# Will this change to a Trainium2 kernel pass its check?

The kernel runs 4 model parts in a row (lintf, samvit, mingru, tinystar) on the 8 cores of one Trainium2 chip. It is written with Tile and Bass and kept as a source tree under src/, which a build step joins into one file. The check builds it, runs it in the instruction-level simulator with the race detector on, and compares the outputs with a reference. The source before the change passes.

## The change

~~~diff
--- a/src/common/exchange.py
+++ b/src/common/exchange.py
@@ -26,7 +26,11 @@
     trigger = pool.remote_dma_broadcast_einops(dst, src, remote_sem=arrived, local_sem=sent, **how)
     if last:
         trigger.wait_op(last[-1].sem, last[-1].count, "sem-ge")
-    return _track(p, arrived, trigger.ins.remote_sem_inc(), dst, sent, pool.remote_dma_broadcast_local_sem_inc, src)
+    out = _track(p, arrived, trigger.ins.remote_sem_inc(), dst, sent, pool.remote_dma_broadcast_local_sem_inc, src)
+    if name not in ("halves0", "all"):
+        for n in range(2, 17, 2):
+            pool.wait_ge(arrived, n)
+    return out
 def gather(p, name, every, mine, ready):
     return _broadcast(p, name, every, mine, ready, repeat="R p f -> S p R f")
 def scatter(p, name, out, mine, ready, pattern="R p S f -> S p R f", **sizes):
--- a/src/samvit/scores.py
+++ b/src/samvit/scores.py
@@ -42,7 +42,8 @@
                 m = (lane if last else lane.quiet).matmul(out[par * 64 : par * 64 + 64, j, :], a, t("s.prT")[:, par, j, :], start=True, stop=True)
         marks.append(m)
     inverse, view = t("s.inverse"), lambda b: p.bank[b].ap[:, 0:384].rearrange("p (j r) -> p j r", j=3)
-    m = p.bank[SUMS].free = p.dve.after(marks[0]).reciprocal(inverse, view(SUMS))
+    m = p.bank[SUMS].free = p.act.after(marks[0]).activation(inverse, view(SUMS), FN.Ln)
+    m = p.act.after(m).activation(inverse, inverse, FN.Exp, scale=-1.0)
     p.bank[MIX].free = p.dve.after(marks[1], m).tensor_tensor(t("s.mT"), view(MIX), inverse, ALU.mult)
     return p.bank[MIX].free
 
~~~

## Review

The change adds waits on the arrived semaphore to exchange.py and moves a reciprocal from p.dve to p.act in scores.py. What does _broadcast set up around the new loop, and what does _track record for the semaphores arrived and sent?

~~~text
$ cat -n src/common/exchange.py | sed -n '1,60p'
1	from concourse.libnrt import CoreAddress, get_dma_mask_from_physical, logical_to_physical_core_id
2	from concourse.replica_groups import get_cc_xor_peer_info
3	from src.common.isa import GROUP
4	from src.common.lanes import Mark
5	CORES_PER_NODE = 128
6	UPPER = 0xFF00
7	TO_FIRST = 4 * 16 + 4 * 8
8	class Sent:
9	    def __init__(self, here, there):
10	        self.here, self.there = here, there
11	def _semaphores(p, name):
12	    return [p.tc.alloc_semaphore(f"{name}_{end}", fresh=True) for end in ("in", "out")]
13	def _track(p, arrived, n, dst, sent, m, src):
14	    p.foreign += [(arrived, n, dst), (sent, m, src)]
15	    return Sent(Mark(sent, m), Mark(arrived, n))
16	def flat(marks):
17	    if isinstance(marks, (list, tuple)):
18	        return [m for part in marks for m in flat(part)]
19	    return [] if marks is None else [marks]
20	def _broadcast(p, name, dst, src, ready, **how):
21	    arrived, sent = _semaphores(p, name)
22	    pool, last = p.nc.gpsimd, flat(ready)
23	    p.pool.after(last[:-1])
24	    if not p.entered:
25	        how["bir_kernel_barrier"], p.entered = GROUP, True
26	    trigger = pool.remote_dma_broadcast_einops(dst, src, remote_sem=arrived, local_sem=sent, **how)
27	    if last:
28	        trigger.wait_op(last[-1].sem, last[-1].count, "sem-ge")
29	    return _track(p, arrived, trigger.ins.remote_sem_inc(), dst, sent, pool.remote_dma_broadcast_local_sem_inc, src)
30	def gather(p, name, every, mine, ready):
31	    return _broadcast(p, name, every, mine, ready, repeat="R p f -> S p R f")
32	def scatter(p, name, out, mine, ready, pattern="R p S f -> S p R f", **sizes):
33	    return _broadcast(p, name, out, mine, ready, rearrange=pattern, sizes=sizes or None)
34	def swap(p, *sends):
35	    ends = [_semaphores(p, name) for name, *_ in sends]
36	    pool = p.nc.gpsimd
37	    for arm in pool.switch_core_id(n=CORES_PER_NODE):
38	        peer = get_cc_xor_peer_info(arm.logical, 4)
39	        for (arrived, sent), (_, theirs, mine, ready) in zip(ends, sends):
40	            for m in flat(ready):
41	                pool.wait_ge(m.sem, m.count)
42	            pool.remote_dma(theirs, mine, remote_sem=arrived, local_sem=sent, pid=peer.peer_pid, routing_id=peer.peer_routing_id, dma_engine_mask=peer.peer_dma_mask & UPPER)
43	    n = bin(peer.peer_dma_mask & UPPER).count("1")
44	    return [_track(p, arrived, n, theirs, sent, n, mine) for (arrived, sent), (_, theirs, mine, _) in zip(ends, sends)]
45	def share(p, name, slots, mine, ready):
46	    ends = [_semaphores(p, f"{name}{k}") for k in range(2)]
47	    pool, sent = p.nc.gpsimd, ends[0][1]
48	    for arm in pool.switch_core_id(n=CORES_PER_NODE):
49	        peer, self_ = get_cc_xor_peer_info(arm.logical, 4), CoreAddress.from_physical(logical_to_physical_core_id(arm.logical))
50	        slot = 1 - arm.logical % 8 // 4
51	        for m in flat(ready):
52	            pool.wait_ge(m.sem, m.count)
53	        for pid, rid, mask in ((peer.peer_pid, peer.peer_routing_id, peer.peer_dma_mask), (self_.pnc, self_.rid, 0xFFFF & ~peer.peer_dma_mask)):
54	            pool.remote_dma(slots[slot], mine, remote_sem=ends[slot][0], local_sem=sent, pid=pid, routing_id=rid, dma_engine_mask=mask)
55	    n = bin(peer.peer_dma_mask).count("1")
56	    p.foreign += [(ends[k][0], n, slots[k]) for k in range(2)] + [(sent, 16, mine)]
57	    return [Mark(end[0], n) for end in ends], Mark(sent, 16)
58	def to_first(p, name, pieces, ready):
59	    arrived, sent = _semaphores(p, name)
60	    pool = p.nc.gpsimd
~~~

Lines 26 and 29 take the count added to arrived from trigger.ins.remote_sem_inc(), and _track stores that count with dst in p.foreign. Where are gather and scatter called, under which names, and where is p.foreign read?

~~~text
$ grep -rnE 'gather\(|scatter\(|_broadcast\(|halves0|foreign|share\(|swap\(|to_first\(' src
src/tinystar/attend.py:16:    ones = t("ident")[0:1, 0:1].to_broadcast([1, 128])
src/tinystar/attend.py:47:    d = p.dve.after(m, inv).tensor_tensor(t("t.mix"), src, t("t.inv").rearrange("p (g a) -> p g a", a=1).to_broadcast([128, 3, 64]), ALU.mult)
src/samvit/mlp.py:60:        sent.append(exchange.scatter(p, f"halves{c}", t(f"s.halves{c}"), t("s.part")[:, C.COLS[c]], m, "R (m S j) c -> S (R m j) c", m=4, j=4))
src/samvit/scores.py:17:    m = bank.free = p.dve.after(m).tensor_tensor(shifted, s, top.rearrange("p (j a) -> p j a", a=1).to_broadcast([128, 3, 128]), ALU.subtract)
src/samvit/scores.py:34:    ones, marks = t("ones").to_broadcast([128, 64]), []
src/schedule.py:52:            states = exchange.gather(p, "states", t("l.states"), t("l.mine").rearrange("p j f -> p (j f)"), mine)
src/schedule.py:66:            (heads,) = exchange.swap(p, ("heads", t("s.other"), t("s.mT").rearrange("p j r -> p (j r)"), mT))
src/schedule.py:70:            other_work = lambda: exchange.to_first(p, "y0", [(slots.by_rank(p.gathered["y0"]), own)], l_mlp.output(p, 1, rest))
src/schedule.py:78:            pieces = exchange.gather(p, "pieces", t("m.pieces"), t("m.piece").rearrange("p k r -> p (k r)"), piece)
src/schedule.py:87:            trail = exchange.scatter(p, "trail", t("m.gT"), t("m.g"), g)
src/schedule.py:97:            exchange.to_first(p, "y1y2", outs, [y1, y2])
src/schedule.py:100:            h2s = exchange.gather(p, "h2s", t("t.h2s"), t("t.h2T").rearrange("p k r -> p (k r)"), h2)
src/schedule.py:102:                p.foreign.append((h2s.here.sem, h2s.here.count, p.gathered[name]))
src/schedule.py:106:            shares = exchange.scatter(p, "shares", t("t.shares"), t("t.part"), part, "R p (S c) -> S p R c")
src/schedule.py:107:            exchange.gather(p, "all", t("t.all"), t("t.y"), t_total.stage(p, shares))
src/common/mm.py:13:    return (p.t("ident")[:n, i : i + 1].to_broadcast([n, rows]), stack[:n, cols])
src/common/mm.py:16:    return (stack[:n, cols], p.t("ident")[:n, i : i + 1].to_broadcast([n, rows]))
src/common/slots.py:8:    ("s.halves0", (128, 512), BF16),
src/common/warm.py:3:    wide = ident.rearrange("p (a n) -> p a n", a=1).to_broadcast([128, 4, 128])
src/common/thin.py:25:    ones = p.t("ones").to_broadcast([128, 128])
src/common/thin.py:29:    return x.rearrange("p (a r) -> p a r", a=1).to_broadcast([128, tiles, rows])
src/common/thin.py:32:    return columns.rearrange("p (k a) -> p k a", a=1).to_broadcast([128, tiles, rows])
src/common/exchange.py:14:    p.foreign += [(arrived, n, dst), (sent, m, src)]
src/common/exchange.py:20:def _broadcast(p, name, dst, src, ready, **how):
src/common/exchange.py:30:def gather(p, name, every, mine, ready):
src/common/exchange.py:31:    return _broadcast(p, name, every, mine, ready, repeat="R p f -> S p R f")
src/common/exchange.py:32:def scatter(p, name, out, mine, ready, pattern="R p S f -> S p R f", **sizes):
src/common/exchange.py:33:    return _broadcast(p, name, out, mine, ready, rearrange=pattern, sizes=sizes or None)
src/common/exchange.py:34:def swap(p, *sends):
src/common/exchange.py:45:def share(p, name, slots, mine, ready):
src/common/exchange.py:56:    p.foreign += [(ends[k][0], n, slots[k]) for k in range(2)] + [(sent, 16, mine)]
src/common/exchange.py:58:def to_first(p, name, pieces, ready):
src/common/exchange.py:75:        p.foreign += [(arrived, len(pieces) * TO_FIRST, gathered), (sent, len(pieces) * 16, mine(0))]
src/common/program.py:34:            self.foreign = []
src/common/program.py:37:            for sem, count, ap in self.foreign:
src/mingru/windows.py:21:        m = (lane if k == 3 else lane.quiet).matmul(out[:, k, :], t("s.halves0")[:, s], t("m.fold")[:, 0 : C.ROWS], start=True, stop=True)
src/mingru/windows.py:28:    a = chain(p, low.ap[:N, :], [(fold, t("s.halves0"))], low.free)
src/mingru/mlp.py:27:    (far,) = exchange.swap(p, ("m_h2", t("m.h2")[:, 1, :], h2T, h2))
src/mingru/mlp.py:42:    (swapped,) = exchange.swap(p, ("m_p", t("m.far"), t("m.pT").rearrange("p k r -> p (k r)"), share))
src/lintf/mix.py:42:    d = p.dve.after(d).tensor_tensor(mixed, both[:, :, :, 0:64], den.to_broadcast([128, 2, 4, 64]), ALU.mult)
(44 lines in all)
~~~

The calls are at schedule.py 52, 78, 87, 100, 106 and 107 and samvit/mlp.py 60. Open hazards: arrived never reaching 16, pool blocked before its own send, a cycle through pool, an inverse read before activation finishes, Ln of zero. Which sends follow the call at schedule.py 52?

~~~text
$ cat -n src/schedule.py | sed -n '1,80p'
1	from contextlib import ExitStack
2	from src.common import consts, exchange, norm, outputs, slots, warm
3	from src.common.isa import ALU, FN
4	from src.common.program import Program
5	from src.lintf import attend as l_attend
6	from src.lintf import loads as l_loads
7	from src.lintf import mix as l_mix
8	from src.lintf import mlp as l_mlp
9	from src.lintf import plan as l_plan
10	from src.mingru import config as m_config
11	from src.mingru import loads as m_loads
12	from src.mingru import mlp as m_mlp
13	from src.mingru import plan as m_plan
14	from src.mingru import scan as m_scan
15	from src.mingru import windows as m_windows
16	from src.samvit import attend as s_attend
17	from src.samvit import loads as s_loads
18	from src.samvit import mlp as s_mlp
19	from src.samvit import plan as s_plan
20	from src.samvit import scores as s_scores
21	from src.tinystar import attend as t_attend
22	from src.tinystar import keys as t_keys
23	from src.tinystar import loads as t_loads
24	from src.tinystar import mlp as t_mlp
25	from src.tinystar import plan as t_plan
26	from src.tinystar import query as t_query
27	from src.tinystar import total as t_total
28	PLAN = [*consts.PLAN, *slots.PLAN, *l_plan.PLAN, *s_plan.PLAN, *m_plan.PLAN, *t_plan.PLAN]
29	def fill(p, core):
30	    s_small, s_weights = s_loads.batches(p, core)
31	    m_small, gates, m_wo, m_mlp_weights = m_loads.batches(p)
32	    t_small, keys, values, t_first, t_late = t_loads.batches(p, core)
33	    for small in (s_small, m_small, t_small):
34	        p.stream.park(small)
35	    for batches in (s_weights, gates, keys, m_wo, m_mlp_weights, t_first, values, t_late):
36	        p.stream.add(batches)
37	def run(tc, ins, outs):
38	    with ExitStack() as stack, tc.manual_schedule():
39	        p = Program(tc, ins, outs, PLAN, stack)
40	        t, nc = p.t, p.nc
41	        p.stream.add(l_loads.batches(p))
42	        side = nc.vector.snap(nc.vector.partition_id() // 4)
43	        p.gathered = slots.gathered(p)
44	        with p.section("stack"):
45	            p.stream.through("l.rows2")
46	            core = nc.sync.partition_id()
47	            fill(p, core)
48	            norm.roots(p)
49	            consts.make(p)
50	            nc.gpsimd.remote_dma_hostgen_rebase()
51	            k, mine = l_attend.stage(p)
52	            states = exchange.gather(p, "states", t("l.states"), t("l.mine").rearrange("p j f -> p (j f)"), mine)
53	            s_attend.empty(p)
54	            p.stream.unpark("s.vec", "s.rows")
55	            p.stream.through("l.down1", after=states.here)
56	            parts = l_mlp.stage(p, l_mix.stage(p, k, states), lambda: s_attend.ahead(p), lambda: s_attend.prepare(p))
57	            norm.roots(p)
58	            rows, ready = l_mlp.send(p, 0, side, parts[0])
59	            p.stream.through("s.up1", after=rows.here)
60	            p.stream.through("s.down0", beside=True)
61	            late = lambda: rest.append(l_mlp.send(p, 1, side, parts[1])[1])
62	            rest = []
63	            qk, v = s_attend.stage(p, l_mlp.output(p, 0, ready), late)
64	            folds = m_windows.prepare(p)
65	            mT = s_scores.stage(p, qk, v)
66	            (heads,) = exchange.swap(p, ("heads", t("s.other"), t("s.mT").rearrange("p j r -> p (j r)"), mT))
67	            p.stream.through("m.gate", after=heads.here)
68	            s_mlp.early(p, mT)
69	            own = lambda rank: t("l.y")[:, 1 - rank // 4, :]
70	            other_work = lambda: exchange.to_first(p, "y0", [(slots.by_rank(p.gathered["y0"]), own)], l_mlp.output(p, 1, rest))
71	            halves, tails = s_mlp.stage(p, heads, other_work)
72	            p.stream.through("m.up", after=halves.here)
73	            ready = m_windows.ahead(p)
74	            doubled = t_keys.double(p)
75	            t_keys.turn(p, range(0, 5), (6, 7, 4, 5), doubled)
76	            piece = m_windows.stage(p, folds, ready, halves.there)
77	            p.act.engine.preload_act_table(FN.Silu)
78	            pieces = exchange.gather(p, "pieces", t("m.pieces"), t("m.piece").rearrange("p k r -> p (k r)"), piece)
79	            p.stream.through("t.wq0", after=pieces.here)
80	            y1 = m_windows.rows(p, tails.there)
~~~

Mark is imported from src/common/lanes.py by exchange.py line 4. How does a lane's after() turn a mark into a wait, and does a lane's own mark on itself give a wait?

~~~text
$ cat -n src/common/lanes.py | sed -n '1,80p'
1	EPOCH = [0]
2	class Mark:
3	    def __init__(self, sem, count):
4	        self.sem, self.count, self.epoch = sem, count, EPOCH[0]
5	class Quiet:
6	    def __init__(self, lane):
7	        self.lane = lane
8	    def __getattr__(self, op):
9	        return lambda *args, **how: self.lane.issue(op, False, args, how)
10	class Lane:
11	    def __init__(self, name, engine, sem):
12	        self.name, self.engine, self.sem = name, engine, sem
13	        self.quiet = Quiet(self)
14	        self.begin()
15	    def begin(self):
16	        self.count, self.covered, self.seen, self.touched = 0, True, {}, {}
17	    def after(self, *marks):
18	        for m in marks:
19	            if isinstance(m, (list, tuple)):
20	                self.after(*m)
21	            elif m is not None and m.epoch == EPOCH[0] and self.seen.get(id(m.sem), 0) < m.count:
22	                self.engine.wait_ge(m.sem, m.count)
23	                self.seen[id(m.sem)] = m.count
24	        return self
25	    def issue(self, op, marked, args, how):
26	        for a in (*args, *how.values()):
27	            tensor = getattr(a, "tensor", None)
28	            if tensor is not None and tensor.name not in self.touched:
29	                self.touched[tensor.name] = a
30	        inst = getattr(self.engine, op)(*args, **how)
31	        self.covered = marked
32	        if not marked:
33	            return None
34	        inst.then_inc(self.sem, 1)
35	        self.count += 1
36	        return Mark(self.sem, self.count)
37	    def __getattr__(self, op):
38	        return lambda *args, **how: self.issue(op, True, args, how)
~~~

The change replaces the reciprocal of scores.py line 45 by two activations. Which matmul fills the SUMS bank, which lines use inverse and the banks before it, and what does the p.act lane do ahead in this file?

~~~text
$ cat -n src/samvit/scores.py | sed -n '1,60p'
1	from src.common.isa import ALU, FN, X
2	from src.common.turn import bf16
3	from src.common.warm import spin
4	from src.samvit.attend import EVEN, ODD
5	MIX, SUMS = 7, 3
6	def scores(p, par, qk):
7	    t, lo, bank = p.t, par * 64, p.bank[(EVEN, ODD)[par]]
8	    for j in range(3):
9	        lane = p.pe.after(qk)
10	        m = (lane if j == 2 else lane.quiet).matmul(bank.ap[:, j * 128 : j * 128 + 128], t("s.qT")[lo : lo + 64, j, :], t("s.kT")[lo : lo + 64, j, :], start=False, stop=True, skip_group_check=True)
11	    return m
12	def weights(p, par, m):
13	    t, bank = p.t, p.bank[(EVEN, ODD)[par]]
14	    s = bank.ap[:, 0:384].rearrange("p (j r) -> p j r", j=3)
15	    top, shifted = t("s.top")[:, par, :], t("s.shifted")[:, par, :, :]
16	    m = p.dve.after(m).tensor_reduce(top, s, X, ALU.max)
17	    m = bank.free = p.dve.after(m).tensor_tensor(shifted, s, top.rearrange("p (j a) -> p j a", a=1).to_broadcast([128, 3, 128]), ALU.subtract)
18	    return p.act.after(m).activation(t("s.pr")[:, par, :, :], shifted, FN.Exp)
19	def turned(p, par, m):
20	    t, bank = p.t, p.bank[par]
21	    dst = bf16(bank)[:, 0:384].rearrange("p (j r) -> p j r", j=3)
22	    for j in range(3):
23	        lane = p.pe.after(m, bank.free)
24	        k = (lane if j == 2 else lane.quiet).transpose(dst[:, j, :], t("s.pr")[:, par, j, :], t("ident"))
25	    bank.free = p.dve.after(k).tensor_copy(t("s.prT")[:, par, :, :], dst) if par == 0 else p.act.after(k).copy(t("s.prT")[:, par, :, :], dst)
26	    return bank.free
27	def stage(p, qk, v):
28	    t = p.t
29	    raw = [scores(p, par, qk) for par in range(2)]
30	    spin(p, 4, 3)
31	    raised = [weights(p, par, raw[par]) for par in range(2)]
32	    ready = [turned(p, par, raised[par]) for par in range(2)]
33	    spin(p, 4, 1)
34	    ones, marks = t("ones").to_broadcast([128, 64]), []
35	    for name in (SUMS, MIX):
36	        out = p.bank[name].ap[:, 0:384].rearrange("p (j r) -> p j r", j=3)
37	        for par in range(2):
38	            for j in range(3):
39	                lane = p.pe.after(ready[par], v, p.bank[name].free)
40	                a = ones if name == SUMS else t("s.v")[:, 2 * j + par, :]
41	                last = par == 1 and j == 2
42	                m = (lane if last else lane.quiet).matmul(out[par * 64 : par * 64 + 64, j, :], a, t("s.prT")[:, par, j, :], start=True, stop=True)
43	        marks.append(m)
44	    inverse, view = t("s.inverse"), lambda b: p.bank[b].ap[:, 0:384].rearrange("p (j r) -> p j r", j=3)
45	    m = p.bank[SUMS].free = p.dve.after(marks[0]).reciprocal(inverse, view(SUMS))
46	    p.bank[MIX].free = p.dve.after(marks[1], m).tensor_tensor(t("s.mT"), view(MIX), inverse, ALU.mult)
47	    return p.bank[MIX].free
~~~

Line 46 orders DVE after both PE and the new Exp mark, and lanes.py line 22 waits on a lane's own semaphore, so the three-step chain Ln, Exp, multiply is ordered. scores.py line 44 names s.inverse, whose type and place were not shown there. Which lines of src place s.inverse and s.mT, and where else do they appear?

~~~text
$ grep -rnE 's\.inverse|FN\.Ln|"s\.mT"|SUMS|preload_act_table|FN =|nc\.gpsimd|p\.pool|\.pool\.' src
src/tinystar/query.py:9:    t, pool = p.t, p.pool
src/tinystar/query.py:18:    pool, t = p.pool.after(free), p.t
src/tinystar/mlp.py:17:    p.act.engine.preload_act_table(FN.Gelu_apprx_tanh)
src/samvit/mlp.py:18:        steps += [(t("s.mT")[:, k, :], t("s.own")[:, k, cols], mT) for k in range(3)]
src/samvit/mlp.py:42:    p.act.engine.preload_act_table(FN.Gelu_apprx_tanh)
src/samvit/plan.py:24:        ("s.mT", (128, 3, 128), BF16),
src/samvit/plan.py:37:        ("s.inverse", (128, 3, 128), F32),
src/samvit/scores.py:5:MIX, SUMS = 7, 3
src/samvit/scores.py:35:    for name in (SUMS, MIX):
src/samvit/scores.py:40:                a = ones if name == SUMS else t("s.v")[:, 2 * j + par, :]
src/samvit/scores.py:44:    inverse, view = t("s.inverse"), lambda b: p.bank[b].ap[:, 0:384].rearrange("p (j r) -> p j r", j=3)
src/samvit/scores.py:45:    m = p.bank[SUMS].free = p.dve.after(marks[0]).reciprocal(inverse, view(SUMS))
src/samvit/scores.py:46:    p.bank[MIX].free = p.dve.after(marks[1], m).tensor_tensor(t("s.mT"), view(MIX), inverse, ALU.mult)
src/samvit/attend.py:11:    m = p.pool.memset(p.t("l.x1z")[:, 1, :], 0.0)
src/samvit/attend.py:12:    m = p.pool.after(m).memset(p.t("s.hank")[32:64, :, :], 0.0)
src/samvit/attend.py:13:    p.empty = p.pool.after(m).memset(p.t("s.hank")[64:128, :, :], 0.0)
src/schedule.py:50:            nc.gpsimd.remote_dma_hostgen_rebase()
src/schedule.py:66:            (heads,) = exchange.swap(p, ("heads", t("s.other"), t("s.mT").rearrange("p j r -> p (j r)"), mT))
src/schedule.py:77:            p.act.engine.preload_act_table(FN.Silu)
src/common/isa.py:5:FN = mybir.ActivationFunctionType
src/common/norm.py:4:    p.act.engine.preload_act_table_set("natural_log_exp_and_others")
src/common/norm.py:7:    m = p.act.after(ready, p.eps_ready).activation(root, total, FN.Ln, bias=p.t("eps")[: root.shape[0], column : column + 1], scale=scale)
src/common/consts.py:15:    pool, ident, flip = p.pool, p.t("ident"), p.t("flip")
src/common/exchange.py:22:    pool, last = p.nc.gpsimd, flat(ready)
src/common/exchange.py:23:    p.pool.after(last[:-1])
src/common/exchange.py:36:    pool = p.nc.gpsimd
src/common/exchange.py:47:    pool, sent = p.nc.gpsimd, ends[0][1]
src/common/exchange.py:60:    pool = p.nc.gpsimd
src/common/program.py:14:        engines = dict(pe=nc.tensor, act=nc.scalar, dve=nc.vector, pool=nc.gpsimd)
src/mingru/windows.py:9:    p.pool.after(p.empty).tensor_tensor(t("m.fold"), ident[:, 0:64], ident[:, 64:128], ALU.add)
src/mingru/windows.py:10:    p.pool.tensor_copy(t("m.order")[:, 0 : C.CRIT], ident[:N, C.REST : C.ROWS])
src/mingru/windows.py:11:    return p.pool.tensor_copy(t("m.order")[:, C.CRIT : C.ROWS], ident[:N, 0 : C.REST])
src/mingru/windows.py:15:    return p.pool.after(m).tensor_scalar(cols[:, C.SHIFTED : C.SHIFTED + 1], cols[:, C.BIAS_F : C.BIAS_F + 1], C.SHIFT, 0.5, ALU.add, ALU.mult)
src/mingru/mlp.py:26:    p.act.engine.preload_act_table(FN.Silu)
src/mingru/scan.py:13:    b = p.pool.after(a).tensor_scalar(feed, th, -0.5, 0.5, ALU.mult, ALU.add)
src/lintf/mlp.py:16:    p.act.engine.preload_act_table(FN.Gelu_apprx_tanh)
src/lintf/attend.py:27:    ones = p.pool.memset(t("l.v")[:, :, 64:65], 1.0)
~~~

A wait at 2, 4, ... below the full count may be met by different senders; the docs may hold the full rule for waits below the last increment. Where do docs describe a semaphore race or waits met by more than one increment?

~~~text
$ grep -rnE 'SemaphoreRace|race detector|which increment|several increments|any subset|intermediate (value|count)' docs
(library or docs, not printed)
~~~

Names that start with halves other than halves0 take the new waits; mlp.py line 60 makes one send for each c. What stands between the pieces it sends?

~~~text
$ cat -n src/samvit/mlp.py | sed -n '25,70p'
25	    t, cols = p.t, p.t("s.cols")
26	    row = p.pairs[RESIDUAL][:, :, :].rearrange("p a f -> p (a f)")[:, 0:768]
27	    root, shift, negated = (t("root")[:, i : i + 1] for i in range(3))
28	    m = statistics(p, row, C.COLS, t("stat"), t("mean"), root, C.EPS, x1, negated)
29	    xn = centred_halves(p, t("s.xn"), p.pairs[RESIDUAL][:, :, :], t("mean"), root, negated, shift, m)
30	    spin(p, 4, 2, after=p.steps[0])
31	    spin(p, 4, 2, after=p.steps[1])
32	    turned = turn(p, t("s.xn"), (6, 0), (SIX[4:6], SIX[0:4]), xn)
33	    marks = []
34	    for lane, bank, m0, tiles in ((p.dve, 0, turned[1], range(0, 4)), (p.act, 6, turned[0], range(4, 6))):
35	        for n, k in enumerate(tiles):
36	            m = scaled(p, lane, t("s.h2T")[:, k, :], bf16(p.bank[bank])[:, n * 128 : n * 128 + 128],
37	                       C.column(cols, C.TILES_M, k, C.GAIN_M), C.column(cols, C.TILES_M, k, C.BIAS_M), m0)
38	        p.bank[bank].free = m
39	        marks.append(m)
40	    spin(p, 4, 4, after=turned[1])
41	    xh = p.act.after(xn).activation(t("s.xh"), row, FN.Copy, scale=0.5)
42	    p.act.engine.preload_act_table(FN.Gelu_apprx_tanh)
43	    p.bank[2 * RESIDUAL].free = p.bank[2 * RESIDUAL + 1].free = xh
44	    return marks, xh
45	def stage(p, heads, gap):
46	    t = p.t
47	    p.stream.unpark("m.vec", "t.vec")
48	    x1 = projected(p, heads)
49	    spin(p, 4, 3)
50	    h2, xh = norm(p, x1)
51	    gap()
52	    hid = up_gelu(p, t("s.hid"), t("s.h2T"), t("s.up"), t("s.cols"), C.BIAS_UP, (0, 1, 6, 7), h2, [p.stream.mark(f"s.up{c}") for c in range(3)])
53	    roots(p)
54	    sent = []
55	    for c, out in enumerate(halves(p, PARTIAL)):
56	        steps = [bias_row(p, t("s.half"), C.ROW_DOWN, C.COLS[c], 128)]
57	        steps += [(t("s.hid")[:, j, :], t("s.down")[:, j, C.COLS[c]], hid[j], p.stream.mark(f"s.down{j // 4}")) for j in range(12)]
58	        m = chain(p, out, steps, p.bank[4 + c].free)
59	        m = p.bank[4 + c].free = p.dve.after(m, xh).tensor_tensor(t("s.part")[:, C.COLS[c]], out, t("s.xh")[:, C.COLS[c]], ALU.add)
60	        sent.append(exchange.scatter(p, f"halves{c}", t(f"s.halves{c}"), t("s.part")[:, C.COLS[c]], m, "R (m S j) c -> S (R m j) c", m=4, j=4))
61	    return sent
~~~

plan.py line 37 gives s.inverse F32 and line 24 gives s.mT BF16. Which bytes does s.inverse take and which other tiles of the plan share its place and time?

~~~text
$ cat -n src/samvit/plan.py | sed -n '1,60p'
1	from src.common.arena import pack
2	from src.common.isa import BF16, F32
3	FIRST, A, M = "l_attend", "s_attend", "s_mlp"
4	PLAN = [
5	    *pack("const", 7360, (FIRST, M), [
6	        ("s.wide", (4, 768), BF16),
7	        ("s.tall", (18, 128), BF16),
8	        ("s.cols", (128, 66), F32),
9	        ("s.rows", (3, 768), BF16),
10	        ("s.half", (3, 768), BF16),
11	    ]),
12	    *pack("w2", 0, (FIRST, M), [
13	        ("s.wq", (128, 6, 384), BF16),
14	        ("s.wk", (128, 6, 384), BF16),
15	        ("s.wv", (128, 6, 384), BF16),
16	        ("s.own", (128, 3, 768), BF16),
17	        ("s.far", (128, 3, 768), BF16),
18	        ("s.up", (128, 6, 1536), BF16),
19	        ("s.down", (128, 12, 768), BF16),
20	    ]),
21	    *pack("w4", 18432, (FIRST, A), [("s.hank", (128, 6, 224), BF16)]),
22	    *pack("act", 0, (A, M), [
23	        ("s.xn", (128, 768), BF16),
24	        ("s.mT", (128, 3, 128), BF16),
25	    ]),
26	    *pack("act", 4096, (A, M), [
27	        ("s.hT", (128, 6, 128), BF16),
28	        ("s.qT", (128, 3, 128), BF16),
29	        ("s.kT", (128, 3, 128), BF16),
30	        ("s.v", (128, 6, 64), BF16),
31	        ("s.top", (128, 2, 3), F32),
32	        ("s.pr", (128, 2, 3, 128), BF16),
33	        ("s.prT", (128, 2, 3, 128), BF16),
34	    ]),
35	    *pack("act", 11392, (A, A), [
36	        ("s.shifted", (128, 2, 3, 128), F32),
37	        ("s.inverse", (128, 3, 128), F32),
38	    ]),
39	    *pack("act", 11392, (M, M), [
40	        ("s.xh", (128, 768), F32),
41	        ("s.h2T", (128, 6, 128), BF16),
42	        ("s.hid", (128, 12, 128), BF16),
43	        ("s.part", (128, 768), BF16),
44	    ]),
45	]
~~~

Bytes of s.inverse are 11392 + 3072 = 14464 to 16000, the range of s.h2T. The bank of SUMS is 3, so its next users matter after its free mark moved to ACT. What do early and projected in mlp.py lines 1 to 24 use?

~~~text
$ cat -n src/samvit/mlp.py | sed -n '1,26p'
1	from src.common import exchange
2	from src.common.gelu import up_gelu
3	from src.common.isa import ALU, FN
4	from src.common.mm import bias_row, chain
5	from src.common.norm import centred_halves, roots, statistics
6	from src.common.turn import bf16, scaled, turn
7	from src.common.vectors import SIX
8	from src.common.warm import spin
9	from src.samvit import config as C
10	RESIDUAL, PARTIAL = 1, 2
11	def halves(p, pair):
12	    return [p.pairs[pair][:, 0, :], p.pairs[pair][:, 1, 0:256]]
13	def early(p, mT):
14	    t, x = p.t, p.t("l.y")[:, 0, :]
15	    for c, out in enumerate(halves(p, RESIDUAL)):
16	        cols = C.COLS[c]
17	        steps = [(t("ident"), x[:, C.CHUNKS[c]]), bias_row(p, t("s.rows"), C.ROW_O, cols, 128)]
18	        steps += [(t("s.mT")[:, k, :], t("s.own")[:, k, cols], mT) for k in range(3)]
19	        chain(p, out, steps, [p.bank[2].free, p.bank[3].free, p.stream.mark("s.own")], part="first")
20	def projected(p, heads):
21	    t = p.t
22	    other = t("s.other").rearrange("p (k r) -> p k r", k=3)
23	    return [chain(p, out, [(other[:, k, :], t("s.far")[:, k, C.COLS[c]]) for k in range(3)], [heads.there, p.stream.mark("s.far")], part="next") for c, out in enumerate(halves(p, RESIDUAL))]
24	def norm(p, x1):
25	    t, cols = p.t, p.t("s.cols")
26	    row = p.pairs[RESIDUAL][:, :, :].rearrange("p a f -> p (a f)")[:, 0:768]
~~~

Line 19 of mlp.py passes bank 3's free mark to chain, so the next user there takes the ACT mark. The docs grep pointed to 05-dma-engines.md line 152 on intermediate values. Does that passage say only that such a value proves nothing about bytes, or that the detector rejects the wait?

~~~text
$ cat -n docs/trainium-docs/engines/05-dma-engines.md | sed -n '138,160p'
(library or docs, not printed)
~~~

Line 152, about the completion semaphore that one DMA raises by 16, says that a value short of 16 does not show which of its bytes are in place; it does not say that the detector rejects lower waits, so the detector's treatment stays open; the remote count of 16 was also not printed. The waits at 2 to 14 on arrived carry the most weight, while lines that were read close the ACT hazard and likely the bank hazard. Does the changed kernel fail on these waits?

## Verdict

1. The change makes Pool wait on arrived at 2, 4, ... 16 after each broadcast except halves0 and all, and moves the reciprocal from DVE to Ln and Exp on ACT.
2. ACT order: lanes.py 22 waits on marks, also a lane's own. Ln follows marks[0], Exp follows Ln, and the DVE multiply follows Exp and marks[1]. Closed.
3. Bank 3: its free mark becomes Ln's, and samvit/mlp.py 19 hands it to chain. Likely closed; chain was not read.
4. s.inverse lies at 11392 + 3072 = 14464, where s.h2T lies later. The matmuls behind marks[0] follow both ready marks (scores.py 39), so earlier DVE work is ordered before Ln. s.h2T likely follows s.mT through the swap. Earlier tiles there were not read.
5. Values: each row's maximum is subtracted (scores.py 17), so the sums are likely at least 1 and Ln is finite; F32 keeps precision.
6. Deadlock: each send precedes its waits in one program order, so no cycle was found. The total from remote_sem_inc was not printed; below 16 Pool would hang. Open, weighed lower.
7. Semaphore race: before, the arrival marks carried the full count (exchange.py 29). Now waits at 2 to 14 can be met by increments of different senders, and later increments are not ordered with those waits. No line read shows the detector's rule. Open, yet it weighs most: likely a semaphore race at the states gather.

Forecast: semaphore race.

## The check

~~~text
tile_stack_lintf_samvit_mingru_tinystar.py: 46 modules, 1718 lines
E   concourse.bass_interp.WorkerRaceCondition: Worker process crashed during simulation: 1 (exit code 1), 2 (exit code 1), 3 (exit code 1), 4 (exit code 1), 5 (exit code 1), 6 (exit code 1), 7 (exit code 1), 8 (exit code 1)
E   Worker 1 raised bass_rust.SemaphoreRace: core 1 (I-274) increments semaphore 137:states_in from 2 to 4 and is ordered neither after Pool (I-279)'s wait for it >= 2 nor after core 0 (I-274) (incremented it to 2), which that wait counted: on hardware it may land first and be what that wait saw instead.
E   (The other workers' errors are in this exception's `raised`, and on stderr.)
1 failed
~~~

## Finding the cause

The output confirms the partial waits: the wait for states_in at 2 counted one sender while another sender's increment from 2 to 4 was not ordered with it. Does one wait on Pool for the complete count of arrivals, in place of the eight, let the check pass?

The message names semaphore states_in, created by _semaphores in src/common/exchange.py for the states gather. Core 1 raises it from 2 to 4; core 0 had raised it to 2. The loop that the change put after _track makes Pool wait for 2 first. Either sender's increment can meet that wait, and core 1's increment is ordered neither after the wait nor after core 0's increment, so the detector reports SemaphoreRace. Before the change the marks on arrived carried only the count returned by trigger.ins.remote_sem_inc(), which _track stores and which likely needs every sender's increment, leaving no choice of increments. The loop's wait at 2, the one that the message names, set off the fault. The Ln and Exp on ACT play no part in this message.

~~~diff
--- a/src/common/exchange.py
+++ b/src/common/exchange.py
@@ -28,8 +28,7 @@
         trigger.wait_op(last[-1].sem, last[-1].count, "sem-ge")
     out = _track(p, arrived, trigger.ins.remote_sem_inc(), dst, sent, pool.remote_dma_broadcast_local_sem_inc, src)
     if name not in ("halves0", "all"):
-        for n in range(2, 17, 2):
-            pool.wait_ge(arrived, n)
+        pool.wait_ge(arrived, out.there.count)
     return out
 def gather(p, name, every, mine, ready):
     return _broadcast(p, name, every, mine, ready, repeat="R p f -> S p R f")
~~~

The SemaphoreRace on states_in should be gone, because Pool's one wait needs the complete count, and the same holds for the other broadcasts. The check likely passes, with Ln and Exp agreeing with the reciprocal within tolerance; an error from elsewhere in the change would be a surprise.

~~~text
tile_stack_lintf_samvit_mingru_tinystar.py: 46 modules, 1717 lines
Relative error of output 0 in the simulator: 3.418e-03
Relative error of output 1 in the simulator: 4.462e-03
Relative error of output 2 in the simulator: 5.462e-03
Relative error of output 3 in the simulator: 6.476e-03
1 passed
~~~

## Why

In src/common/exchange.py the change made Pool wait on arrived at 2, 4 and so on up to 16 after each broadcast except halves0 and all. On states_in, the semaphore of the states gather, Pool's wait for 2 counted core 0's increment, while core 1's increment from 2 to 4 was ordered neither after that wait nor after core 0's increment: SemaphoreRace. The patch replaced only the loop, by one wait for out.there.count, the value of trigger.ins.remote_sem_inc(); Ln and Exp in src/samvit/scores.py stayed, and the check passed. The runs do not test the waits above 2 one by one.

In these runs, a wait on a broadcast's arrived semaphore at 2 failed where senders' increments were unordered, whereas the versions whose arrival marks and waits carried the count from remote_sem_inc() passed.

Read before the verdict: src/common/exchange.py:1-60, src/schedule.py:1-80, src/common/lanes.py:1-80, src/samvit/scores.py:1-60, src/samvit/mlp.py:25-70, src/samvit/plan.py:1-60, src/samvit/mlp.py:1-26, docs/trainium-docs/engines/05-dma-engines.md:138-160.
